# Will this change to a Trainium2 kernel pass its check?

The kernel runs 3 model parts in a row (bitnet, griffin, tinyllama) on the 8 cores of one Trainium2 chip. It is written with Tile and Bass and kept as a source tree under src/, which a build step joins into one file. The check builds it, runs it in the instruction-level simulator with the race detector on, and compares the outputs with a reference. The source before the change passes.

## The change

~~~diff
--- a/src/banks.py
+++ b/src/banks.py
@@ -35,6 +35,6 @@
     "shared": (6,),
     "y2": (2,),
     "tangle": (2,),
-    "warm": (3, 0, 0, 0, 2, 3),
+    "warm": (3, 1, 0, 0, 0, 2, 3),
 }
 
--- a/src/bitnet/layer.py
+++ b/src/bitnet/layer.py
@@ -67,14 +67,15 @@
     return chunks
 def feed_forward(k, x1, handover, meanwhile):
     w = k.stream
-    rest = ffn.rest_weights(k, w["b_wg"], w["b_wu"])
-    meanwhile()
     hidden = [k.tile(f"b_hid{i}") for i in range(4)]
     ffn.clear_rests(k, hidden)
-    keep_warm(k, 2.5)
     with exchange(k, hidden) as ex:
+        rest = ffn.rest_weights(k, w["b_wg"], w["b_wu"])
+        meanwhile()
+        keep_warm(k, 2.5)
         rstd = Rstd(k, "b_n2", handover.rows, D, power=1)
         ffn.up(k, ex, hidden, handover.chunks, rstd, w["b_wg"], w["b_wu"], rest)
+    keep_warm(k, 3.0)
     w.window(IN_DOWN, hidden[1][:, 0, :])
     handover, shared = HandOver(k, ("g_sq", "g_x", "g_row", "g_rows"), 2), Shared(k, hidden, x1[2])
     for n in range(3):
--- a/src/griffin/layer.py
+++ b/src/griffin/layer.py
@@ -9,7 +9,7 @@
 def run(k, y0, handover, rates, conv, last_output, send_next):
     w, x = k.stream, [y0[:, i, :] for i in range(2)]
     u, z = ([k.tile(f"g_{n}{i}") for i in range(2)] for n in "uz")
-    keep_warm(k, 2.5)
+    keep_warm(k, 4.0)
     for tiles, engine in ((range(10), "dve"), (range(10, 16), "act")):
         branches.gain_weights(k, w["g_wu"], tiles, engine)
     branches.gain_weights(k, w["g_wy"], range(8), "act")
@@ -24,7 +24,7 @@
         gates.recurrence(k, ex, z, u, w["g_wr"], w["g_wi"], own_u, side, rates)
     w.window(IN_OUT, z[0][:, 0, 0, :])
     last_output.turn(1)
-    keep_warm(k, 2.0)
+    keep_warm(k, 5.0)
     handover = HandOver(k, ("g_sq1_", "g_x1g", "g_row1", "g_rows1"), 2)
     with exchange(k, handover.outs) as ex:
         x1 = ffn.output_projection(k, ex, handover, z, w["g_wo"], x)
@@ -34,9 +34,9 @@
     with exchange(k, hidden) as ex:
         started = ffn.start_up(k, handover.chunks, Rstd(k, "g_n2", handover.rows, D), w["g_wg"], w["g_wup"])
         ffn.finish_up(k, ex, hidden, handover.chunks, started, w["g_wup"])
-    w.window(IN_PROJECT, hidden[2][:, 0, 0, :])
+    w.window(IN_PROJECT, hidden[1][:, 0, 0, :])
     gathered = k.tile("t_x")
-    keep_warm(k, 3.0)
+    keep_warm(k, 5.0)
     with exchange(k, [gathered]) as ex:
         y = ffn.down(k, hidden, w["g_wd"], x1)
         send_next(ex, gathered, y)
~~~

## Review

The change edits src/banks.py, src/bitnet/layer.py and src/griffin/layer.py. Where under src/ might exchange, keep_warm and window be set?

~~~text
$ grep -rnE 'def (exchange|keep_warm|window|rest_weights|clear_rests|turn|bank|tile)\b|^class |keep_warm|\.window\(|"warm"' src
src/griffin/gates.py:16:class Gates:
src/griffin/layer.py:5:from src.common.warm import keep_warm
src/griffin/layer.py:12:    keep_warm(k, 2.5)
src/griffin/layer.py:19:    w.window(IN_GATES, u[0][:, 0, 0, :])
src/griffin/layer.py:25:    w.window(IN_OUT, z[0][:, 0, 0, :])
src/griffin/layer.py:27:    keep_warm(k, 2.0)
src/griffin/layer.py:31:    w.window(IN_UP2, handover.chunks[0][:, 0, 0, :])
src/griffin/layer.py:33:    keep_warm(k, 3.0)
src/griffin/layer.py:37:    w.window(IN_PROJECT, hidden[2][:, 0, 0, :])
src/griffin/layer.py:39:    keep_warm(k, 3.0)
src/schedule.py:11:from src.common.warm import keep_warm
src/schedule.py:45:        keep_warm(k, 5.0)
src/banks.py:38:    "warm": (3, 0, 0, 0, 2, 3),
src/common/handover.py:4:class HandOver:
src/common/warm.py:8:def keep_warm(k, microseconds: float):
src/common/warm.py:9:    ps = k.arena.bank("warm")
src/common/section.py:1:class Section:
src/common/arena.py:4:class Entry:
src/common/arena.py:25:class Arena:
src/common/arena.py:31:    def tile(self, name: str):
src/common/arena.py:35:    def bank(self, name: str, dtype=F32):
src/common/gated.py:2:class Job:
src/common/stream.py:11:class Weight:
src/common/stream.py:16:class Stream:
src/common/stream.py:38:    def window(self, n, after=None, sent=None):
src/common/consts.py:13:class Consts:
src/common/vectors.py:9:class Vectors:
src/common/vectors.py:24:    def turn(self, k):
src/common/linear.py:2:class Output:
src/common/exchange.py:13:class Exchange:
src/common/exchange.py:53:def exchange(k, outs, gathers=None, stream=None):
src/common/norms.py:28:class Rstd:
src/common/kernel.py:2:class Rank:
src/common/kernel.py:15:class Kernel:
src/common/kernel.py:25:    def tile(self, name):
src/build.py:43:class Module:
src/bitnet/layer.py:11:from src.common.warm import keep_warm, prepare
src/bitnet/layer.py:17:    k.stream.window(START)
src/bitnet/layer.py:74:    keep_warm(k, 2.5)
src/bitnet/layer.py:78:    w.window(IN_DOWN, hidden[1][:, 0, :])
(51 lines in all)
~~~

The first grep lists the Arena with its tile and bank in src/common/arena.py. How does it place SBUF tiles and free them?

~~~text
$ cat -n src/common/arena.py | sed -n '1,80p'
1	from src.common.base import BF, F32, P, size_of
2	LIMIT = 207 * 1024
3	BANK_BYTES = 2048
4	class Entry:
5	    def __init__(self, name, shape, dtype, born, dies):
6	        self.name, self.shape, self.dtype, self.born, self.dies = name, list(shape), dtype, born, dies
7	        size = size_of(dtype)
8	        for n in shape[1:]:
9	            size *= n
10	        self.size = -(-size // 32) * 32
11	        self.offset = None
12	def place(entries: list[Entry], limit: int = LIMIT) -> int:
13	    top, done = 0, []
14	    for e in sorted(entries, key=lambda e: (-e.size, e.born, e.name)):
15	        spot = 0
16	        for other in sorted((o for o in done if o.born <= e.dies and e.born <= o.dies), key=lambda o: o.offset):
17	            if other.offset - spot >= e.size:
18	                break
19	            spot = max(spot, other.offset + other.size)
20	        e.offset = spot
21	        done.append(e)
22	        top = max(top, spot + e.size)
23	    assert top <= limit, f"SBUF plan needs {top} bytes a partition, {limit} are there"
24	    return top
25	class Arena:
26	    def __init__(self, sbuf, psum, entries: list[tuple], banks: dict[str, tuple]):
27	        self.sbuf, self.psum, self.banks, self.uses, self.made = sbuf, psum, banks, {}, {}
28	        self.entries = {e[0]: Entry(*e) for e in entries}
29	        assert len(self.entries) == len(entries), "two entries of one name"
30	        self.top = place(list(self.entries.values()))
31	    def tile(self, name: str):
32	        e = self.entries.pop(name)
33	        self.made[name] = tile = self.sbuf.tile(e.shape, e.dtype, name=name, tag=name, offset=e.offset)
34	        return tile
35	    def bank(self, name: str, dtype=F32):
36	        n = self.uses[name] = self.uses.get(name, -1) + 1
37	        bank = self.banks[name][n % len(self.banks[name])]
38	        shape = [P, BANK_BYTES // size_of(dtype)]
39	        return self.psum.tile(shape, dtype, name=f"{name}_{n}", tag=f"{name}_{bank}", offset=bank * BANK_BYTES)
40	    def half(self, name: str):
41	        return self.bank(name, BF)
42	def usage(entries) -> list[int]:
43	    return [sum(e.size for e in entries if e.born <= s <= e.dies) for s in range(14)]
~~~

The IN_PROJECT window changes its argument from hidden[2] to hidden[1]. What does Stream.window do with that argument, and where do its loads land?

~~~text
$ cat -n src/common/stream.py | sed -n '1,80p'
1	from src.common.base import BF, P
2	from src.common.exchange import reads_gathered
3	RING = 24
4	def weight_plan(name, tiles, columns, parts, born, dies):
5	    return [(f"{name}_{i}", [P, n, columns], BF, born, dies) for i, (_, n) in enumerate(cut(tiles, parts))]
6	def landed_plan(windows):
7	    return [(f"landed{n}", [1, 8], BF, 0, 99) for n in windows]
8	def cut(tiles, parts):
9	    step = -(-tiles // parts)
10	    return [(first, min(step, tiles - first)) for first in range(0, tiles, step)]
11	class Weight:
12	    def __init__(self, tiles, step):
13	        self.tiles, self.step = tiles, step
14	    def __call__(self, tile, columns=slice(None)):
15	        return self.tiles[tile // self.step][:, tile % self.step, columns]
16	class Stream:
17	    def __init__(self, k, loads, windows):
18	        self.k, self.done, self.count = k, {}, 0
19	        self.sems = [k.tc.alloc_semaphore(f"stream{i}") for i in range(RING)]
20	        self.loads, self.windows = dict(loads), windows
21	        assert set(self.loads) == {n.partition(":")[0] for w in windows for n in w}
22	    def issue(self, tile, pairs, reads=(), queue=None):
23	        k, sem = self.k, self.sems[self.count % RING]
24	        self.count += 1
25	        with k.tc.tile_critical(name=f"load{self.count}", done={(sem, 16 * len(pairs)): [t[:] for t in (tile, *reads)]}):
26	            for out, in_ in pairs:
27	                (queue or k.nc.sync).dma_start(out=out, in_=in_).then_inc(sem, 16)
28	    def load(self, item):
29	        name, _, count = item.partition(":")
30	        makers = self.loads[name](self.k)
31	        weight = self.done.setdefault(name, Weight([], 0))
32	        first = len(weight.tiles)
33	        for i in range(first, first + int(count) if count else len(makers)):
34	            tile = self.k.tile(f"{name}_{i}")
35	            self.issue(tile, makers[i](tile))
36	            weight.tiles.append(tile)
37	            weight.step = weight.tiles[0].shape[1]
38	    def window(self, n, after=None, sent=None):
39	        if sent is not None:
40	            tile = self.k.arena.made[sent]
41	            at = (slice(0, 1), *[0] * (len(tile.shape) - 2), slice(0, 8))
42	            source = self.k.zeros if tile.dtype == BF else self.k.consts.ones32
43	            self.k.nc.sync.dma_start(out=tile[at], in_=source[0:1, 0:8])
44	        if after is not None:
45	            tile = self.k.tile(f"landed{n}")
46	            reads_gathered(self.k, self.k.nc.sync.dma_start(out=tile[:], in_=after[0:1, 0:8]))
47	        for item in self.windows[n]:
48	            self.load(item)
49	    def __getitem__(self, name: str):
50	        return self.done[name]
51	def by_rows(pieces, parts, pattern="(k p) c -> p k c", **sizes):
52	    views = [(at, v.rearrange(pattern, **(sizes or dict(p=P))), v.shape[1]) for at, v in pieces]
53	    def part(first, n):
54	        return lambda tile: [(tile[:, :, at : at + width], v[:, first : first + n, :]) for at, v, width in views]
55	    return [part(first, n) for first, n in cut(views[0][1].shape[1], parts)]
56	def sliced(weight, parts):
57	    return lambda k: by_rows([(0, k.ins[weight][:, :])], parts)
58	def grouped(weight, group, parts, run=None):
59	    def load_short(k):
60	        view = k.ins[weight].rearrange("(r p i) c -> i p r c", p=P, i=group)
61	        def part(first, n):
62	            at = [(i, slice(c, c + run)) for i in range(group) for c in range(0, view.shape[3], run)]
63	            return lambda tile: [(tile[:, i::group, c], view[i, :, first : first + n, c]) for i, c in at]
64	        return [part(first, n) for first, n in cut(view.shape[2], parts)]
65	    def load(k):
66	        view = k.ins[weight].rearrange("(r p i) c -> p r (i c)", p=P, i=group)
67	        ranks = view.shape[1]
68	        def part(first, n):
69	            return lambda tile: [(tile[:].rearrange("p (r i) c -> p r (i c)", i=group), view[:, first : first + n])]
70	        return [part(first, n) for first, n in cut(ranks, parts)]
71	    return load_short if run else load
~~~

The first grep showed a keep_warm call of 5.0 at src/schedule.py line 45. In what order does the schedule run the layers, and which function is passed as meanwhile?

~~~text
$ cat -n src/schedule.py | sed -n '1,80p'
1	from src.banks import BANKS
2	from src.bitnet import layer as bitnet
3	from src.bitnet import result as out0
4	from src.bitnet import weights as bitnet_weights
5	from src.bitnet.plan import PLAN as BITNET
6	from src.common import consts, vectors, warm
7	from src.common.arena import Arena
8	from src.common.kernel import Kernel
9	from src.common.outputs import store_on_first
10	from src.common.stream import Stream, landed_plan
11	from src.common.warm import keep_warm
12	from src.griffin import branches, gates
13	from src.griffin import layer as griffin
14	from src.griffin import result as out1
15	from src.griffin import weights as griffin_weights
16	from src.griffin.plan import PLAN as GRIFFIN
17	from src.inputs import VECTOR_ROWS, load_vectors
18	from src.tinyllama import angles, cache, qkv
19	from src.tinyllama import layer as tinyllama
20	from src.tinyllama import weights as tinyllama_weights
21	from src.tinyllama.plan import PLAN as TINYLLAMA
22	from src.windows import LANDED, WINDOWS
23	PLAN = [*consts.PLAN, *warm.PLAN, *landed_plan(LANDED), *vectors.plan(VECTOR_ROWS), *BITNET, *GRIFFIN, *TINYLLAMA]
24	LOADS = [*bitnet_weights.LOADS, *griffin_weights.LOADS, *tinyllama_weights.LOADS]
25	def layers(k):
26	    made = {}
27	    def after_input():
28	        k.vectors = load_vectors(k)
29	        made["angles"] = angles.load(k)
30	    def before_up():
31	        made["rates"], made["conv"] = gates.prepare(k), branches.prepare(k)
32	        made["angles"] = angles.spread(k, made["angles"])
33	    y0, tail, handover, shared = bitnet.run(k, after_input, before_up)
34	    output0, all1, all_shared = out0.Output(k, tail, handover.chunks), k.tile("g_y_all"), k.tile("b_y_shared")
35	    blocks = cache.query_blocks(k)
36	    send_x3 = lambda ex, gathered, y: qkv.send(k, ex, gathered, y)
37	    y1, x3 = griffin.run(k, y0, handover, made["rates"], made["conv"], output0, send_x3)
38	    turned = out1.turn_output(k, y1)
39	    def other_outputs(ex):
40	        out1.send(k, ex, all1, turned)
41	        shared.project(k.stream["b_ws"])
42	        k.nc.gpsimd.tensor_copy(all_shared[:, 0], shared.mine[:])
43	        ex.to_first(all_shared[:], [(lambda r: all_shared[:, r], shared.mine[:])])
44	        store_on_first(k, [*output0.stores(), *out1.stores(k, all1)])
45	        keep_warm(k, 5.0)
46	    def last_stores():
47	        store_on_first(k, shared.stores(all_shared), "act")
48	    tinyllama.run(k, y1, x3, blocks, made["angles"], [all1, all_shared], other_outputs, last_stores)
49	def run(tc, ins, outs):
50	    with tc.sbuf_pool(name="sbuf", bufs=1) as sbuf, tc.psum_pool(name="psum", bufs=1) as psum:
51	        k = Kernel(tc, ins, outs, Arena(sbuf, psum, PLAN, BANKS))
52	        with tc.manual_schedule():
53	            k.stream = Stream(k, LOADS, WINDOWS)
54	            layers(k)
~~~

The edit moves rest_weights into the exchange of the hidden tiles in bitnet/layer.py. What do rest_weights, clear_rests and up in src/bitnet/ffn.py read and write?

~~~text
$ cat -n src/bitnet/ffn.py | sed -n '1,80p'
1	from src.bitnet.config import OWN_HIDDEN, REST, REST_AT, REST_ROWS, T, hidden_chunks, model_chunks
2	from src.bitnet.wo import COLUMNS
3	from src.common.base import AF, OP, P
4	from src.common.gated import Job, run
5	from src.common.linear import Output
6	from src.common.stream import Weight
7	MAIN = 256
8	def rest_weights(k, wg, wu):
9	    tiles = [k.tile(f"b_wr_{i}") for i in range(5)]
10	    for tile, gate, lift in zip(tiles, wg.tiles, wu.tiles):
11	        k.nc.gpsimd.memset(tile[:, :, REST:REST_AT], 0.0)
12	        for at, source in ((0, gate), (REST_AT, lift)):
13	            k.nc.gpsimd.tensor_copy(tile[:, :, at : at + REST], source[:, :, OWN_HIDDEN - REST :])
14	    return Weight(tiles, 4)
15	def clear_rests(k, gathered):
16	    k.nc.vector.memset(gathered[3][32:REST_AT], 0.0)
17	def activate(r3):
18	    def steps(s, job, ready):
19	        nc, (a, b, c), n = s.k.nc, job.scratch, job.result.shape[0]
20	        if n == P:
21	            relu = s.signal(nc.scalar.activation(a[:], job.gate, AF.Relu), "act")
22	            s.wait(nc.scalar, relu)
23	            s.wait(nc.vector, s.signal(nc.scalar.activation(b[:], a[:], AF.Square), "act"))
24	            scaled = s.signal(nc.vector.tensor_tensor(c[:], b[:], r3[:], op=OP.mult), "dve")
25	            lift = job.lift
26	        else:
27	            s.wait(nc.scalar, *ready)
28	            copied = s.signal(nc.scalar.copy(a[:n], job.lift), "act")
29	            s.wait(nc.vector, *ready)
30	            once = s.signal(nc.vector.scalar_tensor_tensor(b[:n], job.gate, 0.0, r3[:n], op0=OP.max, op1=OP.mult), "dve")
31	            s.wait(nc.vector, once)
32	            scaled = s.signal(nc.vector.scalar_tensor_tensor(c[:n], job.gate, 0.0, b[:n], op0=OP.max, op1=OP.mult), "dve")
33	            lift, ready = a[:n], [copied]
34	        s.wait(nc.vector, *ready, scaled)
35	        return s.signal(nc.vector.tensor_tensor(job.result, lift, c[:n], op=OP.mult), "dve")
36	    return steps
37	def up(k, ex, gathered, chunks, rstd, wg, wu, wr):
38	    sources = model_chunks(chunks)
39	    every = [s for chunk in sources for s in chunk]
40	    banks = [k.arena.bank("gu") for _ in range(6)]
41	    gates, lifts = ([Output(banks[at + i][:, 0:T], w, slice(i, 3 * P, 3)) for i in range(3)] for at, w in ((0, wg), (3, wu)))
42	    for n, chunk in enumerate(sources):
43	        for gate in gates:
44	            gate.add(k, chunk, n == 2)
45	    rstd.totals()
46	    lifts[0].add(k, every[:16], False)
47	    r3 = rstd.spread()
48	    lifts[0].add(k, every[16:], True)
49	    mine = [k.tile(f"b_hid_mine{i}") for i in range(4)]
50	    scratch = [[k.tile(f"b_h_{n}{i}") for n in "abc"] for i in range(4)]
51	    jobs = [
52	        Job(gates[i].view, lifts[i], every if i else None, scratch[i], mine[i][:], mine[i], [banks[i], banks[3 + i]])
53	        for i in range(3)
54	    ]
55	    bank = k.arena.bank("rest")
56	    last = Output(bank[:REST_ROWS, 0:T], wr, slice(0, REST_ROWS))
57	    rest, lift = mine[3][:REST], last.view[REST_AT:REST_ROWS]
58	    jobs.append(Job(last.view[0:REST], last, every, scratch[3], rest, mine[3], [bank], lift))
59	    run(k, "b_up", jobs, activate(r3), [*wu.tiles, *wr.tiles, *chunks, r3])
60	    for out, source in zip(gathered[:3], mine):
61	        ex.gather(out[:], source[:])
62	    ex.gather_all([(gathered[3][0:REST, 1:9, :], rest), (gathered[3][REST_AT:REST_ROWS, 0:8, :], rest)])
63	def down(k, chunks, weights, x1, done):
64	    main, tail = k.tile("b_y_main_mine"), k.tile("b_y_tail_mine")
65	    outputs = [Output(k.arena.bank("down")[:, 0:T], weights, c) for c in COLUMNS[:2]]
66	    sources = hidden_chunks(chunks)
67	    for n in range(3):
68	        for out in outputs:
69	            out.add(k, sources[n], False)
70	    for i, out in enumerate(outputs):
71	        out.add(k, sources[3], True)
72	        k.nc.vector.tensor_tensor(main[:, i, :], out.view[:, 0:MAIN], x1[i][:, 0:MAIN], op=OP.add)
73	        done(i, main)
74	    for i, out in enumerate(outputs):
75	        k.nc.vector.tensor_tensor(tail[:, i, :], out.view[:, MAIN:], x1[i][:, MAIN:], op=OP.add)
76	    return main, tail
~~~

Stream.window issues one small sync-queue copy out of its after tile and then the loads of windows[n]. Which weights does IN_PROJECT load, and which sit in the neighbouring windows?

~~~text
$ cat -n src/windows.py | sed -n '1,60p'
1	START, AFTER_MIX, IN_UP, IN_DOWN, IN_BRANCHES, IN_GATES, IN_OUT, IN_UP2, IN_PROJECT = range(9)
2	WINDOWS = [
3	    ["b_wk", "b_wv", "b_wq", "b_wo"],
4	    ["b_wg"],
5	    ["b_wu", "g_wu:1", "b_wd"],
6	    ["g_wu:1", "g_wy:1"],
7	    ["g_wy:1", "g_wr", "g_wi:1"],
8	    ["g_wi:1", "g_wg:3", "g_wo"],
9	    ["g_wg:1", "g_wup:1"],
10	    ["g_wup:3", "g_wd"],
11	    ["t_wk", "t_wv", "t_wq", "t_kp_raw", "t_vp_raw", "t_wo", "b_ws"],
12	]
13	LANDED = range(IN_UP, len(WINDOWS))
~~~

Arena.place shares bytes only among entries whose born and dies steps do not overlap. Which entries does src/griffin/plan.py give for hidden, the senders and the weights?

~~~text
$ cat -n src/griffin/plan.py | sed -n '1,80p'
1	from src.common.base import BF, F32, P
2	from src.common.norms import rstd_plan
3	from src.common.stream import weight_plan
4	from src.griffin.config import OWN, OWN_HIDDEN, T
5	TWO, FOUR = range(2), range(4)
6	PLAN = [
7	    *weight_plan("g_wu", 16, OWN, 2, 2, 6),
8	    *weight_plan("g_wy", 16, OWN, 2, 2, 6),
9	    *weight_plan("g_wr", 16, OWN, 2, 3, 7),
10	    *weight_plan("g_wi", 16, OWN, 2, 3, 7),
11	    *weight_plan("g_wo", 16, OWN, 2, 3, 8),
12	    *weight_plan("g_wg", 16, OWN_HIDDEN, 4, 4, 9),
13	    *weight_plan("g_wup", 16, OWN_HIDDEN, 4, 5, 9),
14	    *weight_plan("g_wd", 32, OWN, 2, 5, 10),
15	    ("g_rate", [P, 2], F32, 3, 7),
16	    ("g_half_b", [P, 4], F32, 3, 7),
17	    *[(f"g_table{i}", [P, 1], F32, 6, 9) for i in range(3)],
18	    *[(f"g_sq{i}", [P, T], BF, 5, 6) for i in TWO],
19	    *[(f"g_x{i}", [P, 8, 1, T], BF, 5, 8) for i in TWO],
20	    ("g_row", [1, T], F32, 5, 6),
21	    ("g_rows", [8, T], F32, 5, 6),
22	    *rstd_plan("g_n1", T, 6, 6),
23	    *[(f"g_side_in{i}", [P, T], F32, 6, 6) for i in TWO],
24	    *[(f"g_side{i}", [P, T], F32, 6, 7) for i in TWO],
25	    ("g_bias", [P, 2], F32, 3, 6),
26	    *[(f"g_wide{i}", [P, T + 3], F32, 3, 6) for i in TWO],
27	    *[(f"g_conv{i}_{j}", [P, T], F32, 6, 7) for i in TWO for j in FOUR],
28	    ("g_u_mine", [P, 2, T], BF, 6, 7),
29	    *[(f"g_u{i}", [P, 8, 1, T], BF, 6, 7) for i in TWO],
30	    *[(f"g_{n}{i}", [P, T], F32, 7, 7) for i in TWO for n in ("tr", "ti", "keep", "minus", "left", "root", "g1", "feed", "trail")],
31	    ("g_z_mine", [P, 2, T], BF, 6, 8),
32	    *[(f"g_z{i}", [P, 8, 1, T], BF, 6, 8) for i in TWO],
33	    *[(f"g_x1_{i}", [P, T], F32, 8, 10) for i in TWO],
34	    *[(f"g_x1_mine{i}", [P, T], BF, 8, 9) for i in TWO],
35	    *[(f"g_sq1_{i}", [P, T], BF, 8, 8) for i in TWO],
36	    *[(f"g_x1g{i}", [P, 8, 1, T], BF, 8, 9) for i in TWO],
37	    ("g_row1", [1, T], F32, 8, 9),
38	    ("g_rows1", [8, T], F32, 8, 9),
39	    *rstd_plan("g_n2", T, 9, 9),
40	    *[(f"g_h_{n}{i}", [P, T], F32, 9, 9) for n in "abc" for i in FOUR],
41	    *[(f"g_hid_mine{i}", [P, T], BF, 9, 10) for i in FOUR],
42	    *[(f"g_hid{i}", [P, 8, 1, T], BF, 9, 10) for i in FOUR],
43	    ("g_y", [P, 2, T], BF, 10, 12),
44	    ("g_y_mine", [P, 2, OWN], BF, 11, 12),
45	    ("g_y_all", [P, 8, 2, OWN], BF, 11, 13),
46	]
~~~

The rest of feed_forward is unread, as is the function that hands meanwhile to it. What follows IN_DOWN, and how is the layer assembled?

~~~text
$ cat -n src/bitnet/layer.py | sed -n '78,115p'
78	    w.window(IN_DOWN, hidden[1][:, 0, :])
79	    handover, shared = HandOver(k, ("g_sq", "g_x", "g_row", "g_rows"), 2), Shared(k, hidden, x1[2])
80	    for n in range(3):
81	        shared.take(n)
82	    with exchange(k, handover.outs) as ex:
83	        def done(i, y):
84	            ex.gather(handover.chunks[i][:], y[:, i, :])
85	            handover.square(i, y[:, i, :])
86	        y, tail = ffn.down(k, hidden, w["b_wd"], x1, done)
87	        handover.send_squares(ex)
88	    shared.take(3)
89	    w.window(IN_BRANCHES, handover.chunks[0][:, 0, 0, :])
90	    return y, tail, handover, shared
91	def run(k, after_input, meanwhile):
92	    x, gain, table, mask = load(k, after_input)
93	    own = embed.load_own_input(k)
94	    k.vectors.load_cut(k)
95	    hT, rstd = turned_input(k, x, gain)
96	    chunks = attention(k, hT, rstd, table, mask)
97	    k.stream.window(AFTER_MIX, sent="b_mix_mine1")
98	    xT = embed.turn_own_input(k, *own)
99	    k.vectors.turn(k)
100	    handover = HandOver(k, ("b_sq", "b_x1g", "b_row", "b_rows"), 3)
101	    with exchange(k, handover.outs) as ex:
102	        x1 = wo.output_projection(k, ex, handover, chunks, k.stream["b_wo"], xT)
103	    k.stream.window(IN_UP, handover.chunks[0][:, 0, :])
104	    return feed_forward(k, x1, handover, meanwhile)
~~~

In src/griffin/layer.py the IN_PROJECT window follows ffn.finish_up and stands before ffn.down. What do start_up, finish_up, output_projection and down issue?

~~~text
$ cat -n src/griffin/ffn.py | sed -n '1,80p'
1	from src.common.base import AF, OP
2	from src.common.gated import Job, run
3	from src.common.linear import Output, waves
4	from src.griffin.config import HIDDEN_COLUMNS, OWN_COLUMNS, T, chunk_sources
5	def output_projection(k, ex, handover, chunks, weights, x):
6	    x1 = []
7	    def done(i):
8	        mine = k.tile(f"g_x1_mine{i}")
9	        x1.append(k.tile(f"g_x1_{i}"))
10	        k.nc.vector.scalar_tensor_tensor(x1[i][:], outputs[i].view, k.vectors("griffin_b_o", i), x[i], op0=OP.add, op1=OP.add)
11	        k.nc.vector.tensor_scalar(mine[:], x1[i][:], k.vectors("griffin_g_m", i), None, op0=OP.mult)
12	        ex.gather(handover.chunks[i][:], mine[:])
13	        handover.square(i, x1[i][:])
14	    outputs = [Output(k.arena.bank("go")[:, 0:T], weights, OWN_COLUMNS[i]) for i in range(2)]
15	    waves(k, outputs, chunk_sources(chunks), 1, done)
16	    handover.send_squares(ex)
17	    return x1
18	def activate(r):
19	    def steps(s, job, ready):
20	        nc, (a, b, c) = s.k.nc, job.scratch
21	        s.wait(nc.scalar, s.signal(nc.vector.tensor_tensor(a[:], job.gate, r[:], op=OP.mult), "dve"))
22	        s.wait(nc.vector, s.signal(nc.scalar.activation(b[:], a[:], AF.Gelu_apprx_tanh), "act"))
23	        scaled = s.signal(nc.vector.tensor_tensor(c[:], b[:], r[:], op=OP.mult), "dve")
24	        s.wait(nc.vector, *ready, scaled)
25	        return s.signal(nc.vector.tensor_tensor(job.result, job.lift, c[:], op=OP.mult), "dve")
26	    return steps
27	def start_up(k, chunks, rstd, wg, wup):
28	    first, rest = chunk_sources(chunks)
29	    banks = [k.arena.bank("gu") for _ in range(6)]
30	    gates = [Output(banks[i // 2][:, i % 2 * T : (i % 2 + 1) * T], wg, HIDDEN_COLUMNS[i], i % 2 == 0) for i in range(4)]
31	    lifts = [Output(banks[2 + i][:, 0:T], wup, HIDDEN_COLUMNS[i]) for i in range(4)]
32	    for gate in gates:
33	        gate.add(k, first, False)
34	    gates[0].add(k, rest, True)
35	    rstd.totals()
36	    for gate in gates[1:]:
37	        gate.add(k, rest, True)
38	    r = rstd.spread()
39	    lifts[0].add(k, first + rest, True)
40	    mine = [k.tile(f"g_hid_mine{i}") for i in range(4)]
41	    jobs = []
42	    for i, (gate, lift) in enumerate(zip(gates, lifts)):
43	        scratch, used = [k.tile(f"g_h_{n}{i}") for n in "abc"], [banks[2 + i], *(banks[:2] if i == 3 else [])]
44	        jobs.append(Job(gate.view, lift, first + rest if i else None, scratch, mine[i][:], mine[i], used))
45	    return jobs, r, mine
46	def finish_up(k, ex, gathered, chunks, started, wup):
47	    jobs, r, mine = started
48	    run(k, "g_up", jobs, activate(r), [*wup.tiles, *chunks, r])
49	    for chunk, source in zip(gathered, mine):
50	        ex.gather(chunk[:], source[:])
51	def down(k, chunks, weights, x1):
52	    y = k.tile("g_y")
53	    def finish(i):
54	        k.nc.vector.tensor_tensor(y[:, i, :], outputs[i].view, x1[i][:], op=OP.add)
55	    outputs = [Output(k.arena.bank("gd")[:, 0:T], weights, OWN_COLUMNS[i]) for i in range(2)]
56	    waves(k, outputs, chunk_sources(chunks), 3, finish)
57	    return y
~~~

bitnet/ffn.py passes banks and mine tiles to gated.run, and its declared reads include chunks and r3. Which accesses in gated.run are ordered by Tile and which by its own semaphores?

~~~text
$ cat -n src/common/gated.py | sed -n '1,70p'
1	from src.common.section import Section
2	class Job:
3	    def __init__(self, gate, output, sources, scratch, result, whole, banks, lift=None):
4	        self.gate, self.output, self.sources, self.scratch = gate, output, sources, scratch
5	        self.result, self.whole, self.banks = result, whole, banks
6	        self.lift = output.view if lift is None else lift
7	def run(k, name, jobs, activate, reads):
8	    with Section(k, name, ("pe", "act", "dve")) as s:
9	        for job in jobs:
10	            ready = []
11	            if job.sources is not None:
12	                ready = [s.signal(job.output.add(k, job.sources, True, in_section=True), "pe")]
13	            mark = activate(s, job, ready)
14	            if job.whole is not None:
15	                s.finished(job.whole, mark)
16	            for tile in (*job.scratch, *job.banks):
17	                s.finished(tile)
18	        for tile in reads:
19	            s.finished(tile)
~~~

The windows list shows that IN_PROJECT loads the t_ weights and caches. Which steps does src/tinyllama/plan.py give them, so that their overlap with earlier tiles can be placed?

~~~text
$ cat -n src/tinyllama/plan.py | sed -n '1,70p'
1	from src.common.base import BF, F32, P
2	from src.common.stream import weight_plan
3	from src.tinyllama.config import KEYS, MINE, OWN, PAIRS, SEQUENCES, TILES
4	PLAN = [
5	    *weight_plan("t_wq", 16, 512, 2, 9, 11),
6	    *weight_plan("t_wk", 16, 64, 1, 9, 11),
7	    *weight_plan("t_wv", 16, 64, 1, 9, 11),
8	    *weight_plan("t_wo", 16, OWN, 1, 10, 13),
9	    *[(f"t_kp_raw_{i}", [P, 8, TILES * 64], BF, 10, 11) for i in range(3)],
10	    *[(f"t_vp_raw_{i}", [P, 8, TILES * 64], BF, 10, 12) for i in range(3)],
11	    *[(f"t_kp{i}", [P, 4, TILES, 2, 64], BF, 11, 11) for i in range(3)],
12	    *[(f"t_vp{i}", [P, 4, TILES, 2, 64], BF, 11, 12) for i in range(3)],
13	    ("t_kT", [P, PAIRS, KEYS], BF, 11, 12),
14	    ("t_angle_row", [1, 2, 64], BF, 0, 4),
15	    ("t_angle_bf", [MINE, 2, 64], F32, 4, 11),
16	    ("t_ones_row", [1, MINE], BF, 4, 4),
17	    ("t_q_block", [P, 13 * P], BF, 5, 12),
18	    ("t_x_mine", [P, 4, SEQUENCES], BF, 10, 11),
19	    ("t_x", [P, 8, 4, SEQUENCES], BF, 10, 11),
20	    ("t_x_half", [P, 8, 4, MINE], BF, 11, 11),
21	    ("t_sq", [P, 8, 2, MINE], BF, 11, 11),
22	    ("t_rstd", [MINE, 2], F32, 11, 11),
23	    ("t_rope_a", [MINE, 9, 64], F32, 11, 11),
24	    ("t_rope_b", [MINE, 9, 64], F32, 11, 11),
25	    ("t_roped", [MINE, 9, 2, 64], BF, 11, 11),
26	    ("t_v_new", [MINE, 64], BF, 11, 12),
27	    ("t_v_row", [1, MINE, 64], BF, 11, 12),
28	    *[(f"t_p{i}", [P, KEYS], BF, 12, 12) for i in range(2)],
29	    *[(f"t_stat{i}", [P, 7], F32, 12, 12) for i in range(2)],
30	    *[(f"t_pT{i}", [P, TILES, n], BF, 12, 12) for i, n in ((0, 128), (1, 64))],
31	    *[(f"t_pT_new{i}", [1, n], BF, 12, 12) for i, n in ((0, 128), (1, 64))],
32	    ("t_mix_mine", [P, 4, MINE], BF, 12, 12),
33	    ("t_mix", [P, 8, 4, MINE], BF, 11, 13),
34	    ("t_mix_both", [P, 4, 4, 2, MINE], BF, 13, 13),
35	    ("t_x_tokens", [SEQUENCES, OWN], F32, 11, 13),
36	    ("t_y", [SEQUENCES, OWN], BF, 13, 13),
37	    ("t_y_all", [SEQUENCES, 8, OWN], BF, 11, 13),
38	]
~~~

In gated.run each scratch, bank, g_wup and chunk is handed to Section.finished: which counts must a later writer, such as an IN_PROJECT load, wait for?

~~~text
$ cat -n src/common/section.py | sed -n '1,60p'
1	class Section:
2	    def __init__(self, k, name, engines):
3	        self.k, self.name = k, name
4	        self.sems = {e: k.section_semaphore(e) for e in engines}
5	        self.count = dict.fromkeys(engines, 0)
6	        self.tiles = {}
7	    def __enter__(self):
8	        self.done = {}
9	        self.guard = self.k.tc.tile_critical(name=self.name, done=self.done)
10	        self.guard.__enter__()
11	        return self
12	    def signal(self, inst, engine) -> tuple[str, int]:
13	        inst.then_inc(self.sems[engine], 1)
14	        self.count[engine] += 1
15	        return engine, self.count[engine]
16	    def wait(self, on, *marks):
17	        for engine, value in marks:
18	            on.wait_ge(self.sems[engine], value)
19	    def finished(self, tile, *marks):
20	        for mark in marks or [(engine, None) for engine in self.sems]:
21	            self.tiles.setdefault(mark, []).append(tile)
22	    def __exit__(self, *error):
23	        if error[0] is None:
24	            for engine, total in self.count.items():
25	                assert total, f"{self.name}: {engine} never signals"
26	                ends = self.tiles.pop((engine, None), [])
27	                self.tiles.setdefault((engine, total), []).extend(ends)
28	            for (engine, value), tiles in sorted(self.tiles.items()):
29	                self.done[self.sems[engine], value] = [t[:] for t in tiles]
30	        return self.guard.__exit__(*error)
~~~

Section.finished hands a tile without a mark to the final pe, act and dve counts, so Tile is given the ends of the g_up section. How the source of a send is released stays open.

## Verdict

1. The change opens the hidden exchange before rest_weights and meanwhile, adds a warm call after it, lengthens others and gates IN_PROJECT on hidden[1].
2. Pool order: the exchange now opens before the rest_weights copies. Those need b_wu, gated by handover chunk 0 of the earlier exchange, so no cycle was found. The first gather still comes at the end of ffn.up.
3. IN_PROJECT: g_hid and g_hid_mine live to step 10, so loads born at 9 or 10 cannot cover them. Section.finished makes loads wait for the final counts on scratch. A peer's hidden[1] needs this core's x1 chunks and rows.
4. The risk that weighs most is still open: the earlier opening of the exchange could let peers write hidden over a source still being sent. The release of a source was not read. Weighed as open, it likely comes out safe.

Forecast: passes.

## The check

~~~text
tile_stack_bitnet_griffin_tinyllama.py: 51 modules, 1856 lines
Relative error of output 0 in the simulator: 5.014e-03
Relative error of output 1 in the simulator: 6.483e-03
Relative error of output 2 in the simulator: 6.536e-03
1 passed
~~~

## What the pass rests on

The check passed, so the order of the hidden tiles before rest_weights is safe as planned. That likely rests on the steps of b_wg and b_wu in the plan. What do the docs say about a tile whose offset overlaps one that is still read later?

~~~text
$ grep -rnE 'overlap|offset=|released|waiting for tile slot' docs
(library or docs, not printed)
~~~

The sizes of b_wg and hidden depend on constants that were not read. Which values do T and OWN_HIDDEN have?

~~~text
$ grep -rnE '^[A-Z_, ]+ = ' src
src/griffin/gates.py:4:FLOOR = 2.0**-100
src/griffin/config.py:2:T = 256
src/griffin/config.py:3:D = 2048
src/griffin/config.py:4:OWN = 256
src/griffin/config.py:5:OWN_HIDDEN = 512
src/griffin/config.py:6:TOKENS = token_tiles(T)
src/griffin/config.py:7:OWN_COLUMNS = [slice(i, OWN, 2) for i in range(2)]
src/griffin/config.py:8:HIDDEN_COLUMNS = [slice(i, OWN_HIDDEN, 4) for i in range(4)]
src/griffin/plan.py:5:TWO, FOUR = range(2), range(4)
src/griffin/plan.py:6:PLAN = [
src/griffin/weights.py:2:LOADS = [
src/windows.py:2:WINDOWS = [
src/windows.py:13:LANDED = range(IN_UP, len(WINDOWS))
src/schedule.py:23:PLAN = [*consts.PLAN, *warm.PLAN, *landed_plan(LANDED), *vectors.plan(VECTOR_ROWS), *BITNET, *GRIFFIN, *TINYLLAMA]
src/schedule.py:24:LOADS = [*bitnet_weights.LOADS, *griffin_weights.LOADS, *tinyllama_weights.LOADS]
src/banks.py:1:BANKS = {
src/inputs.py:3:GRIFFIN_VECTORS = [f"griffin_{n}" for n in ("b_y", "b_u", "rate", "b_r", "b_i", "b_o", "g_m")]
src/inputs.py:4:GRIFFIN_WEIGHTS = [f"griffin_{n}" for n in ("w_y", "w_u", "w_r", "w_i", "w_o", "w_mgate", "w_mup", "w_mdown")]
src/inputs.py:5:VECTOR_ROWS = 22
src/common/warm.py:2:WIDTH = 512
src/common/warm.py:3:MICROSECONDS = 0.265
src/common/warm.py:4:PLAN = [("warm_zeros", [P, WIDTH], BF, 0, 99)]
src/common/base.py:4:AF, OP = mybir.ActivationFunctionType, mybir.AluOpType
src/common/base.py:5:X = mybir.AxisListType.X
src/common/base.py:7:P = 128
src/common/base.py:8:RANKS = 8
src/common/base.py:9:GROUP = [list(range(RANKS))]
src/common/base.py:10:SHARD = ("core_a", "core_b", "hbm")
src/common/arena.py:2:LIMIT = 207 * 1024
src/common/arena.py:3:BANK_BYTES = 2048
src/common/stream.py:3:RING = 24
src/common/consts.py:2:NEG = -1.0e30
src/common/consts.py:3:PLAN = [
src/common/exchange.py:5:GATHER = "R p c -> S p R c"
src/common/exchange.py:6:GATHER_ROWS = "R p c -> S (R p) c"
src/common/exchange.py:7:SENDS = "sends"
src/common/norms.py:3:EPS = 1.0e-6
src/tinyllama/config.py:1:SEQUENCES = 48
src/tinyllama/config.py:2:MINE = 24
src/tinyllama/config.py:3:PAIRS = 12
(81 lines in all)
~~~

A kernel may choose the place of an SBUF or PSUM tile with offset=, and such tiles may share bytes; lines 48 to 61 of docs/trainium-docs/programming-models/02-tile.md deal with this. What does a first write wait for if the overlapped tile has later readers?

~~~text
$ cat -n docs/trainium-docs/programming-models/02-tile.md | sed -n '46,68p'
(library or docs, not printed)
~~~

The page answers that a first write waits until earlier tiles on its bytes had their last use. OWN_HIDDEN of bitnet and the offsets were not shown, so an overlap with b_wg is likely, not worked out. Does the build stop when the plan frees b_wg one step early?

After the change clear_rests writes a part of hidden[3], and the exchange announces the four hidden tiles, before rest_weights reads b_wg, and ffn.up reads b_wg later still. The plan makes this safe by letting b_wg live to step 4, the step in which the hidden tiles are born, so that place keeps their bytes apart. With b_wg ending at step 3, a hidden tile likely lands on a b_wg tile; its first write or the ready signal then waits for the last use of b_wg, which stands behind it in program order.

~~~diff
--- a/src/bitnet/plan.py
+++ b/src/bitnet/plan.py
@@ -5,7 +5,7 @@
 THREE = range(3)
 WIDTH = (T, T, HALF)
 ROWS = [
-    *[(f"b_wg_{i}", [P, 4, OWN_HIDDEN], BF, 0, 4) for i in range(5)],
+    *[(f"b_wg_{i}", [P, 4, OWN_HIDDEN], BF, 0, 3) for i in range(5)],
     *[(f"b_wu_{i}", [P, 4, OWN_HIDDEN], BF, 0, 4) for i in range(5)],
     *[(f"b_wr_{i}", [P, 4, REST_ROWS], BF, 3, 4) for i in range(5)],
     *[(f"b_wd_{i}", [P, 8, 256], BF, 1, 5) for i in THREE],
~~~

Deadlock at the build: Tile's scheduler should report instructions or tile slots that wait on each other, likely naming a b_hid tile or the exchange's signal and a b_wg tile. The simulator should not start.

~~~text
tile_stack_bitnet_griffin_tinyllama.py: 51 modules, 1856 lines
Relative error of output 0 in the simulator: 5.014e-03
Relative error of output 1 in the simulator: 6.483e-03
Relative error of output 2 in the simulator: 6.536e-03
1 passed
~~~

The kernel passed with b_wg ending at step 3, so no fatal overlap arose; whether any bytes were shared was not shown. The bank of the added warm call has no unknown offset: tot and the second warm entry are both bank 1. Does the build stop when that call stands between the two uses of tot?

The added warm call takes the second warm entry, bank 1, where the tot tile of Rstd also lies. What guards it is its place after ffn.up, behind the last use of tot in norms.spread. Moved between rstd.totals and rstd.spread, it keeps bank 1, and its first matmul must wait for the last use of tot, the scalar copy. That copy needs the matmul of norms.spread, which stands behind the warm matmuls on PE. Each waits for the other, so the scheduler should find a cycle.

~~~diff
--- a/src/bitnet/ffn.py
+++ b/src/bitnet/ffn.py
@@ -4,6 +4,7 @@
 from src.common.gated import Job, run
 from src.common.linear import Output
 from src.common.stream import Weight
+from src.common.warm import keep_warm
 MAIN = 256
 def rest_weights(k, wg, wu):
     tiles = [k.tile(f"b_wr_{i}") for i in range(5)]
@@ -44,6 +45,7 @@
             gate.add(k, chunk, n == 2)
     rstd.totals()
     lifts[0].add(k, every[:16], False)
+    keep_warm(k, 3.0)
     r3 = rstd.spread()
     lifts[0].add(k, every[16:], True)
     mine = [k.tile(f"b_hid_mine{i}") for i in range(4)]
--- a/src/bitnet/layer.py
+++ b/src/bitnet/layer.py
@@ -75,7 +75,6 @@
         keep_warm(k, 2.5)
         rstd = Rstd(k, "b_n2", handover.rows, D, power=1)
         ffn.up(k, ex, hidden, handover.chunks, rstd, w["b_wg"], w["b_wu"], rest)
-    keep_warm(k, 3.0)
     w.window(IN_DOWN, hidden[1][:, 0, :])
     handover, shared = HandOver(k, ("g_sq", "g_x", "g_row", "g_rows"), 2), Shared(k, hidden, x1[2])
     for n in range(3):
~~~

Deadlock at the build: Tile's scheduler should report that the warm tile, likely warm_1 in bank 1, waits for the release of the tot tile, whose later matmul stands behind it. The simulator should not start.

~~~text
tile_stack_bitnet_griffin_tinyllama.py: 51 modules, 1857 lines
E   concourse.bass_interp.DeadlockException: Deadlock detected!
E   Tile warm_1_1086 (needed by I-1087, InstMatmult from src/common/warm.py:11) is waiting for a slot of tag 'warm_1' (without tag= or offset=, a tile's tag is its name) of pool 'psum' (bufs=1); live tiles on the bytes of that tag's free slots: tot_0_1061.
E   If tiles on the same bytes must be live at the same time, give one of them other bytes, for example with offset= or a larger ring window.
Core 0 deadlocked waiting for tile slot warm_1_1086 (space=PSUM, bytes=262144, tag=Some("warm_1_psum_98")) in I-1087
(cores stuck: [0]; every core's waits and its program are in check.log)
1 failed
~~~

## Why

The changed kernel passed, and one run isolates part of why. The added keep_warm takes warm_1 in bank 1, the bank of tot, and stands after ffn.up, behind rstd.totals and rstd.spread. Moved between those two, it deadlocked Tile's scheduler at the build: warm_1_1086 waited for a slot while tot_0_1061 was live. The runs do not isolate the earlier exchange, the longer warm calls or the IN_PROJECT gate on hidden[1].

The first try slipped in taking the pass to rest on b_wg living to step 4, with no offsets shown: with b_wg ending at step 3 in src/bitnet/plan.py the kernel still passed.

In these runs, warm matmuls in tot's bank held after ffn.up and deadlocked between the two uses of tot, while the source before the change had no warm entry in that bank.

Read before the verdict: src/common/arena.py:1-80, src/common/stream.py:1-80, src/schedule.py:1-80, src/bitnet/ffn.py:1-80, src/windows.py:1-60, src/griffin/plan.py:1-80, src/bitnet/layer.py:78-115, src/griffin/ffn.py:1-80, src/common/gated.py:1-70, src/tinyllama/plan.py:1-70, src/common/section.py:1-60.
